# Will this change to a Trainium2 kernel pass its check?

The kernel runs 3 model parts in a row (tinystar, lstm, stablelm) on the 8 cores of one Trainium2 chip. It is written with Tile and Bass and kept as a source tree under src/, which a build step joins into one file. The check builds it, runs it in the instruction-level simulator with the race detector on, and compares the outputs with a reference. The source before the change passes.

## The change

~~~diff
--- a/src/common/core.py
+++ b/src/common/core.py
@@ -18,4 +18,8 @@
         bank, ones = self.arena.bank(role, [P, 4, P], F32, turn=turn), self.consts.ones[:]
         for _ in range(n):
             self.nc.tensor.matmul(bank[:], ones, ones.unsqueeze(1).to_broadcast([P, 4, P]), start=True, stop=True)
+    def warm_on(self, moving, n, role):
+        bank = self.arena.bank(role, [P, 512], F32)
+        for _ in range(n):
+            self.nc.tensor.matmul(bank[:], self.consts.ones[:], moving, start=True, stop=True)
 
--- a/src/common/exchange.py
+++ b/src/common/exchange.py
@@ -4,14 +4,15 @@
 from src.common.types import CORES, GROUP
 class Gather:
     def __init__(self, core, outs, stream=None):
-        self.outs = outs
-        self.manager = core.tc.collective(replica_groups=GROUP, shared_outs=outs, sems=len(outs), stream=stream)
+        self.outs, self.local_inc = outs, core.nc.gpsimd.remote_dma_broadcast_local_sem_inc
+        self.manager = core.tc.collective(replica_groups=GROUP, shared_outs=outs, sems=2 * len(outs), stream=stream)
         self.collective = self.manager.__enter__()
     def send(self, parts, pattern, sizes=None):
         cc, sent = self.collective, []
-        for recv, out, mine in zip(cc.sems, self.outs, parts):
-            inc = cc.remote_dma_broadcast_einops(out, mine, remote_sem=recv, repeat=pattern, sizes=sizes)
-            sent.append((recv, inc, out))
+        for recv, local, out, mine in zip(cc.sems[::2], cc.sems[1::2], self.outs, parts):
+            form = dict(repeat=pattern, sizes=sizes, local_sem=local)
+            sent.append((recv, cc.remote_dma_broadcast_einops(out, mine, remote_sem=recv, **form), out))
+            cc.wait_inc(local, self.local_inc, acquire_for_writing=[mine])
         marks = [cc.wait_inc(recv, inc, acquire=[out]) for recv, inc, out in sent]
         self.manager.__exit__(None, None, None)
         return marks
--- a/src/loads.py
+++ b/src/loads.py
@@ -18,6 +18,6 @@
         Gate("xt"), sq,
         Gate("state0"), sk,
         Gate("state1"), sv, so,
-        Gate("rows1"), *values,
+        Gate("rows"), *values,
     ]
 
--- a/src/lstm/layer.py
+++ b/src/lstm/layer.py
@@ -1,6 +1,6 @@
 from src.common.types import BF16, P
 from src.lstm.config import SEQS, STEPS
-from src.lstm.output import BATCHES, EARLY, early_rows, order_inputs, own_inputs, project_rows, send_rows, store_early_rows, store_rows
+from src.lstm.output import BATCHES, EARLY, order_inputs, own_inputs, project_rows, send_rows, share_rows, store_early_rows, store_rows
 from src.lstm.state import turn_state
 from src.lstm.step import Gates, NextState
 def run(core, loaded, xt, out, between):
@@ -9,10 +9,10 @@
     stream = core.stream
     w_in, w_back, w_o = stream.get("w_in"), stream.get("w_back"), stream.get("lstm_o")
     x_mine, raws = own_inputs(core, xt)
-    late = core.arena.tile("y1_mine", [SEQS, STEPS - EARLY, P], BF16, at=512, name="y1_mine_late")
+    mine_rows = core.arena.tile("y1_mine", [SEQS, STEPS, P], BF16, name="y1_mine")
     gates = Gates(core, 0)
     gates.drive(xt, w_in)
-    early, sent = [], []
+    early, sent = None, []
     for t in range(STEPS):
         gates.recur(state, w_back)
         cell, mine = gates.close(cell)
@@ -22,20 +22,19 @@
             gates.drive(xt, w_in)
         if t == 1:
             order_inputs(core, x_mine, raws)
-        if 0 < t <= EARLY:
-            early.append(early_rows(core, t - 1, x_mine, before, w_o))
-        elif t > EARLY:
-            project_rows(core, t - 1, x_mine, before, w_o, late[:, t - 1 - EARLY, :])
+        if t:
+            project_rows(core, t - 1, x_mine, before, w_o, mine_rows[:, t - 1, :])
+        if t == EARLY:
+            early = share_rows(core, mine_rows[:, 0:EARLY, :])
         between(t, early)
         if t in BATCHES:
-            sent.append((BATCHES[t], send_rows(core, BATCHES[t], late[:, BATCHES[t] - EARLY : t - EARLY, :])))
+            sent.append((BATCHES[t], send_rows(core, BATCHES[t], mine_rows[:, BATCHES[t] : t, :])))
         if t + 1 < STEPS:
             following = NextState(core, t + 1)
         if t == EARLY + 1:
-            for step, rows in enumerate(early):
-                store_early_rows(core, step, rows, out)
-    project_rows(core, STEPS - 1, x_mine, state, w_o, late[:, STEPS - 1 - EARLY, :])
+            store_early_rows(core, early, out)
+    project_rows(core, STEPS - 1, x_mine, state, w_o, mine_rows[:, STEPS - 1, :])
     first = BATCHES[STEPS]
-    sent.append((first, send_rows(core, first, late[:, first - EARLY :, :])))
+    sent.append((first, send_rows(core, first, mine_rows[:, first:, :])))
     return lambda: [store_rows(core, first, rows, out) for first, rows in sent]
 
--- a/src/lstm/output.py
+++ b/src/lstm/output.py
@@ -26,16 +26,17 @@
     for k in range(KT):
         nc.tensor.matmul(bank[:], state[:, k, :], w_o[:, k, :], start=False, stop=k == KT - 1)
     nc.vector.tensor_copy(out, bank[:])
-def early_rows(core, t, x_mine, state, w_o):
-    rows = core.arena.tile("y1", [SEQS, 8, P], BF16, at=2048 * t, name=f"y1_{t}")
-    exchange = Gather(core, [rows[:]], "rows")
-    mine = core.arena.tile("y1_mine", [SEQS, P], BF16, at=256 * t, name=f"y1_mine{t}")
-    project_rows(core, t, x_mine, state, w_o, mine[:])
-    (mark,) = exchange.send([mine[:]], "R (c j) u -> S (j c) R u", sizes={"c": 8})
-    core.stream.open(f"rows{t}", mark)
+def share_rows(core, mine):
+    rows = core.arena.tile("y1", [SEQS, 8, EARLY, P], BF16, name="y1_early")
+    exchange = Gather(core, [rows[:].rearrange("s r t u -> s r (t u)")], "rows")
+    flat = mine.rearrange("s t u -> s (t u)")
+    (mark,) = exchange.send([flat], "R (c j) f -> S (j c) R f", sizes={"c": 8})
+    core.stream.open("rows", mark)
     return rows
-def store_early_rows(core, t, rows, out):
-    core.nc.sync.dma_start(out=out[SEQS * t : SEQS * (t + 1), :], in_=rows[:].rearrange("s r u -> s (r u)"))
+def store_early_rows(core, rows, out):
+    for t in range(EARLY):
+        step = out[SEQS * t : SEQS * (t + 1), :].rearrange("s (r u) -> s r u", u=P)
+        core.nc.sync.dma_start(out=step, in_=rows[:, :, t, :])
 def send_rows(core, first, mine):
     n = mine.shape[1]
     rows = core.nc.dram_tensor(f"y1_from{first}", [SEQS * n, 8 * P], BF16)
--- a/src/lstm/state.py
+++ b/src/lstm/state.py
@@ -23,5 +23,6 @@
     turned = arena.bank("odd", [P, SEQS], BF16, name="c0_bank")
     nc.tensor.transpose(turned[:], c0[:], eye[0:SEQS, 0:SEQS])
     nc.vector.tensor_copy(cell[:], turned[:])
+    core.warm(8, "rows")
     return state, cell
 
--- a/src/schedule.py
+++ b/src/schedule.py
@@ -1,5 +1,6 @@
 from contextlib import ExitStack
 from src.common.core import Core
+from src.common.types import ACT
 from src.common.stream import Stream
 from src.common.vectors import Columns, Rows
 from src.loads import bulk
@@ -12,7 +13,7 @@
 from src.tinystar import handover
 from src.tinystar import layer as tinystar
 from src.tinystar import weights as tinystar_weights
-BUDGET = (2.3, 2.3, 5, 6, 6, 6, 6, 6)
+BUDGET = (1.2, 1.2, 7, 6, 6, 6, 6, 6)
 def run(tc, ins, outs):
     with ExitStack() as stack:
         core = Core(stack, tc)
@@ -38,15 +39,16 @@
         y0 = handover.round_output(core, x)
         handover.send_input(core, y0, handover_exchange)
         keys.role = "late"
-        keys.turn_groups(1)
+        core.nc.scalar.preload_act_table(ACT.Exp)
+        keys.turn_groups(2)
         core.spare.add(keys.task())
         sent = []
         def between(t, rows):
             if t == 2:
-                core.spare.add(stablelm.task(core, keys, angles, rows[0], rows[1], outs[2]))
+                core.spare.add(stablelm.task(core, keys, angles, rows, outs[2]))
             core.spare.fill(BUDGET[t])
             if t < 2:
-                core.warm(6, "odd")
+                core.warm(8, "odd")
             if t == 2:
                 sent.append(handover.send_output(core, y0))
             if t == 4:
--- a/src/stablelm/layer.py
+++ b/src/stablelm/layer.py
@@ -3,13 +3,14 @@
 from src.stablelm.config import MINE
 from src.stablelm.output import output, own_rows
 from src.stablelm.weights import cast_angles
-def task(core, keys, angles, first, second, out):
+def task(core, keys, angles, rows, out):
     arena, nc = core.arena, core.nc
-    x = project.take_rows(core, first, second)
+    angles = cast_angles(core, angles)
+    x = project.take_rows(core, rows)
     h = project.normed(core, x)
     yield 5.0
     bank = yield from project.queries_keys_values(core, h)
-    qk = project.rotated(core, bank, cast_angles(core, angles))
+    qk = project.rotated(core, bank, angles)
     v_new = arena.tile("v_new", [P, MINE], BF16, name="v_new")
     nc.vector.tensor_copy(v_new[:], bank[:, 2, :])
     new = project.new_scores(core, qk)
--- a/src/stablelm/project.py
+++ b/src/stablelm/project.py
@@ -2,10 +2,11 @@
 from src.common.norm import normalize
 from src.common.types import ACT, ALU, BF16, F32, P, X
 from src.stablelm.config import BLOCKS, EPS, HEAD, HEADS, MINE, ROTARY, SEQS, UNIQUE
-def take_rows(core, first, second):
+def take_rows(core, rows):
     x = core.arena.tile("sx", [P, UNIQUE], BF16, name="sx")
-    core.nc.gpsimd.tensor_copy(x[0:96, :], first[:].rearrange("s r u -> s (r u)"))
-    core.nc.vector.tensor_copy(x[96:P, :], second[0:32, :, :].rearrange("s r u -> s (r u)"))
+    core.nc.scalar.copy(x[96:P, :].rearrange("s (r u) -> s r u", r=8), rows[0:32, :, 1, :])
+    core.nc.vector.tensor_copy(x[0:96, :].rearrange("s (r u) -> s r u", r=8), rows[:, :, 0, :])
+    core.warm_on(x[:, 0:512], 8, "odd")
     return x
 def normed(core, x):
     arena, nc = core.arena, core.nc
~~~

## Review

The diff renames the gate rows1 to rows, fuses the y1_mine tiles into one and the y1 tiles into one, and adds matmuls on the banks of roles rows and odd. This grep asks where the roles y1, y1_mine, sx, rows and odd are placed or named in src/, and which code opens or waits on a gate.

~~~text
$ grep -rnE '"(y1|y1_mine|sx|rows|odd|late)"|y1_mine|Gate\(|\.open\(|def (bank|tile|open|warm)|Gather\(|warm\(' src
src/main.py:18:def tile_stack_tinystar_lstm_stablelm_kernel(tc, ins, outs):
src/tinystar/handover.py:11:def open_handover(core):
src/tinystar/handover.py:16:    return tiles, Gather(core, [t[:].rearrange("p r k m -> p r (k m)") for t in tiles])
src/tinystar/handover.py:28:    core.stream.open("xt", marks[1])
src/tinystar/layer.py:27:    core.warm(16, "wide")
src/tinystar/layer.py:30:        exchange = Gather(core, [every[:]])
src/tinystar/layer.py:43:            core.warm(3, "total")
src/tinystar/layer.py:46:            core.warm(4, "total")
src/tinystar/project.py:28:    core.stream.open(f"kv{i}", mark)
src/tinystar/attend.py:10:    def bank(self, role, shape, dtype, name):
src/tinystar/attend.py:92:        self.core.warm(4, "total", turn=order[0] + 1)
src/schedule.py:27:        core.rows = Rows(core, "rows", tinystar_weights.row_vectors(ins), core.nc.scalar)
src/schedule.py:40:        keys.role = "late"
src/schedule.py:49:                core.warm(6, "odd")
src/common/arena.py:8:    def tile(self, spot, shape, dtype, at=0, name=None):
src/common/arena.py:14:    def bank(self, role, shape, dtype, turn=0, name=None):
src/common/core.py:17:    def warm(self, n, role, turn=0):
src/common/stream.py:17:    def open(self, name, mark):
src/common/consts.py:46:def tile_split():
src/common/plan.py:44:    ("rows", 9728),
src/common/plan.py:56:    ("y1_mine", 2048),
src/common/plan.py:57:    ("y1", 4096),
src/common/plan.py:61:    ("sx", 2048),
src/common/plan.py:106:    "rows": (4, 1, 1),
src/common/plan.py:107:    "late": (5, 1, 2),
src/common/plan.py:109:    "odd": (7, 1, 1),
src/lstm/step.py:50:        self.exchange = Gather(core, [self.tile[:]], "state")
src/lstm/step.py:53:        self.core.stream.open(f"state{self.t}", mark)
src/lstm/output.py:23:    bank = core.arena.bank("rows", [SEQS, P], F32, name=f"y1_{t}_bank")
src/lstm/output.py:30:    rows = core.arena.tile("y1", [SEQS, 8, P], BF16, at=2048 * t, name=f"y1_{t}")
src/lstm/output.py:31:    exchange = Gather(core, [rows[:]], "rows")
src/lstm/output.py:32:    mine = core.arena.tile("y1_mine", [SEQS, P], BF16, at=256 * t, name=f"y1_mine{t}")
src/lstm/output.py:35:    core.stream.open(f"rows{t}", mark)
src/lstm/layer.py:12:    late = core.arena.tile("y1_mine", [SEQS, STEPS - EARLY, P], BF16, at=512, name="y1_mine_late")
src/lstm/state.py:16:        bank = arena.bank("late", [P, KT // 2, SEQS], BF16, turn=half, name=f"h0_bank{half}")
src/lstm/state.py:23:    turned = arena.bank("odd", [P, SEQS], BF16, name="c0_bank")
src/loads.py:15:        Gate("kv0"), o0, *up0[:2], *keys[0:2], *up0[2:], *down0[:2], kv1, *down0[2:], keys[2], q1, *keys[3:5], o1, up1[0],
src/loads.py:16:        Gate("kv1"), *keys[5:8], up1[1], *keys[8:10], *up1[2:], keys[10], *down1[:2], keys[11], down1[2], *keys[12:16], down1[3],
src/loads.py:18:        Gate("xt"), sq,
src/loads.py:19:        Gate("state0"), sk,
(52 lines in all)
~~~

The grep showed the roles in src/common/plan.py (rows, late and odd at lines 106 to 109, y1_mine, y1 and sx at lines 56 to 61) and the gate's opener at src/common/stream.py line 17. This read of plan.py asks which bytes and banks these names hold and how large their slots are.

~~~text
$ cat -n src/common/plan.py | sed -n '36,115p'
36	    ("x", 3072),
37	    ("xn", 1536),
38	    ("h", 1536),
39	    ("kv_all", 2048),
40	    ("pt", 3072),
41	    ("mix", 1536),
42	    ("mixed", 768),
43	    ("hid", 6144),
44	    ("rows", 9728),
45	    ("wkv", 1536),
46	])
47	_share("const_raw", "hid")
48	_share("kv", "mixed")
49	_share("x_first", "mix")
50	_share("gains_rows", "x")
51	_share("y0t", "hid")
52	_late = _lay(_work, [
53	    ("xt", 9216),
54	    ("x_mine", 1536),
55	    ("step", 3456),
56	    ("y1_mine", 2048),
57	    ("y1", 4096),
58	    ("y0", 1536),
59	    ("values", 8192),
60	    ("y1_spare", 2560),
61	    ("sx", 2048),
62	    ("query_blocks", 2048),
63	    ("v_new", 512),
64	    ("scores", 2048),
65	    ("top", 256),
66	    ("spread_max", 512),
67	])
68	_share("x_raw", "query_blocks")
69	_share("y2_mine", "v_new")
70	_share("smix", "spread_max")
71	LATE_WEIGHTS = {"sk": 0, "sv": 8192, "w_in": 36864, "w_back": 45056, "lstm_o": 53248, "so": 55296, "sq": 63488}
72	_gap = _ring + 16384
73	_lay(_gap, [
74	    ("sxn", 2048),
75	    ("sh", 4096),
76	    ("qk", 2048),
77	    ("turning", 1024),
78	    ("product", 1024),
79	    ("sq", 512),
80	    ("angles_cast", 64),
81	], _gap + 20480)
82	_lay(_gap, [
83	    ("shifted", 2048),
84	    ("weight_blocks", 4096),
85	    ("new_diagonal", 1024),
86	    ("srec", 2048),
87	    ("smix_half", 2048),
88	    ("sx_mine", 512),
89	    ("smix_all", 4096),
90	    ("y2", 4096),
91	], _gap + 20480)
92	def values_spot(group):
93	    if group < 2:
94	        return "values", 4096 * group
95	    if group < 4:
96	        return "ring", LATE_WEIGHTS["sq"] + 4096 * (group - 2)
97	    return ("ring", 4096 * (group - 4)) if group < 8 else ("keys", 4096 * (group - 8))
98	BANKS = {
99	    "wide": (0, 2, 2),
100	    "queries": (0, 1, 2),
101	    "turn_keys": (2, 1, 2),
102	    "narrow": (4, 1, 2),
103	    "total": (6, 1, 2),
104	    "up": (4, 1, 4),
105	    "gates": (0, 1, 4),
106	    "rows": (4, 1, 1),
107	    "late": (5, 1, 2),
108	    "qkv": (5, 2, 1),
109	    "odd": (7, 1, 1),
110	}
~~~

Plan.py gave y1_mine 2048 bytes, y1 4096, sx 2048, angles_cast a slot inside the ring, rows bank 4, late 5 to 6, odd 7. Following Stream.open from the grep, this read of stream.py asks how the gate name rows reaches the loads and what the stream's queue order blocks.

~~~text
$ cat -n src/common/stream.py | sed -n '1,60p'
1	from src.common.order import SYNC
2	from src.common.plan import SLOT, SLOTS
3	from src.common.types import BF16
4	SEMAPHORES = 12
5	RUN, SHORT_RUN = 1536, 256
6	class Load:
7	    def __init__(self, name, shape, parts, spot=None, at=0, run=RUN):
8	        self.name, self.shape, self.parts, self.spot, self.at, self.run = name, shape, parts, spot, at, run
9	class Gate:
10	    def __init__(self, name):
11	        self.name = name
12	class Stream:
13	    def __init__(self, core, items):
14	        self.core, self.items, self.next, self.slot, self.count = core, list(items), 0, 0, 0
15	        self.landed = [core.tc.alloc_semaphore(f"landed{i}") for i in range(SEMAPHORES)]
16	        self.tiles, self.marks, self.gate = {}, {}, None
17	    def open(self, name, mark):
18	        self.marks[name] = mark
19	    def start(self, name):
20	        while name not in self.tiles:
21	            self._step()
22	    def run_ahead(self, count):
23	        for _ in range(count):
24	            if self.next == len(self.items) or (isinstance(self.items[self.next], Gate) and self.items[self.next].name not in self.marks):
25	                return
26	            self._step()
27	    def get(self, name, ahead=4):
28	        self.start(name)
29	        self.run_ahead(ahead)
30	        return self.tiles[name]
31	    def _step(self):
32	        item, core = self.items[self.next], self.core
33	        self.next += 1
34	        if isinstance(item, Gate):
35	            self.gate = self.marks[item.name]
36	            return
37	        if item.spot is None:
38	            spot, at = "ring", self.slot % SLOTS * SLOT
39	            self.slot += 1
40	        else:
41	            spot, at = item.spot, item.at
42	        tile = core.arena.tile(spot, item.shape, BF16, at=at, name=f"w_{item.name}")
43	        landed = self.landed[self.count % SEMAPHORES]
44	        self.count += 1
45	        done = {(landed, 16 * len(item.parts)): [tile[:]]}
46	        with core.tc.tile_critical(name=f"load_{item.name}", done=done) as section:
47	            for pick, source in item.parts:
48	                core.nc.sync.dma_start(out=pick(tile), in_=source, max_dma_last_dim=item.run).then_inc(landed, 16)
49	        if self.gate is not None:
50	            core.tc.add_manual_dep(section, self.gate.ins.name, SYNC, reason="bulk loads wait for the exchange")
51	        self.tiles[item.name] = tile
52	def whole(tile):
53	    return tile[:]
~~~

Plan.py gave the slots, not the order of their use. From the hunk on src/schedule.py, this read asks when BUDGET, keys.turn_groups, warm, the spare tasks and the between function run against the handover exchange and the LSTM.

~~~text
$ cat -n src/schedule.py | sed -n '14,75p'
14	from src.tinystar import weights as tinystar_weights
15	BUDGET = (2.3, 2.3, 5, 6, 6, 6, 6, 6)
16	def run(tc, ins, outs):
17	    with ExitStack() as stack:
18	        core = Core(stack, tc)
19	        stack.enter_context(tc.manual_schedule())
20	        x = tinystar.load_tokens(core, ins)
21	        core.stream = Stream(core, bulk(core, ins))
22	        core.stream.start("q0")
23	        core.load_consts()
24	        core.consts.load("eye")
25	        core.gains = Columns(core, "gains", 6, tinystar_weights.column_vectors(ins), core.nc.scalar)
26	        core.consts.cast("eye")
27	        core.rows = Rows(core, "rows", tinystar_weights.row_vectors(ins), core.nc.scalar)
28	        core.consts.load("step", "spread", "split")
29	        late = []
30	        def load_rest():
31	            core.stable_gains = Columns(core, "stable_gains", 8, stablelm_weights.column_vectors(ins), core.nc.gpsimd)
32	            rows = lstm_weights.row_vectors(ins, core.pid) + stablelm_weights.row_vectors(ins)
33	            core.rows_late = Rows(core, "rows_late", rows, core.nc.gpsimd)
34	            late.extend([lstm_state.load_state(core, ins), stablelm_weights.load_angles(core, ins)])
35	        keys = Keys(core, "turn_keys")
36	        x, (xt, handover_exchange) = tinystar.run(core, x, load_rest, keys.turn_groups)
37	        loaded, angles = late
38	        y0 = handover.round_output(core, x)
39	        handover.send_input(core, y0, handover_exchange)
40	        keys.role = "late"
41	        keys.turn_groups(1)
42	        core.spare.add(keys.task())
43	        sent = []
44	        def between(t, rows):
45	            if t == 2:
46	                core.spare.add(stablelm.task(core, keys, angles, rows[0], rows[1], outs[2]))
47	            core.spare.fill(BUDGET[t])
48	            if t < 2:
49	                core.warm(6, "odd")
50	            if t == 2:
51	                sent.append(handover.send_output(core, y0))
52	            if t == 4:
53	                handover.store_output(core, sent[0], outs[0])
54	        store_rest = lstm.run(core, loaded, xt, outs[1], between)
55	        store_rest()
56	        core.spare.finish()
~~~

stream.py showed that a load waits for the mark of its gate at line 50, and schedule.py that rows was indexed at t equal to 2. The exchange hunk adds a local semaphore and a wait_inc with acquire_for_writing. This grep asks where lib/ defines these.

~~~text
$ grep -rnE 'remote_dma_broadcast_local_sem_inc|remote_dma_broadcast_einops|acquire_for_writing|def wait_inc|def collective\(|class .*Collective|local_sem' lib/concourse
(library or docs, not printed)
~~~

The lib grep pointed to lib/concourse/tile_rust.pyi lines 672 and 828 and open_sends.py line 654, which concern sends with a local semaphore, and did not show wait_inc of the Tile collective. From the Gather hits at src/lstm/step.py lines 50 to 53, this read asks what a step sends, and what its state gates wait for.

~~~text
$ cat -n src/lstm/step.py | sed -n '1,60p'
1	from src.common.exchange import Gather
2	from src.common.types import ACT, ALU, BF16, F32, P
3	from src.lstm.config import KT, SEQS
4	I, F, G, O = range(4)
5	def inputs(xt, t, k):
6	    part, t = (xt[0], t) if t < 2 else (xt[1], t - 2)
7	    return part[:, :, k % 6, 12 * t : 12 * (t + 1)]
8	class Gates:
9	    def __init__(self, core, t):
10	        self.core, self.t = core, t
11	        turn = 2 * (t % 2)
12	        self.banks = [core.arena.bank("gates", [P, 2, SEQS], F32, turn=turn + j, name=f"gates{t}{j}") for j in range(2)]
13	    def part(self, gate):
14	        return self.banks[gate // 2][:, gate % 2, :]
15	    def matmul(self, gate, lhsT, rhs, start=False, stop=False):
16	        self.core.nc.tensor.matmul(self.part(gate), lhsT, rhs, start=start, stop=stop, skip_group_check=True)
17	    def drive(self, xt, w_in):
18	        core = self.core
19	        ones = core.consts.ones[0:1, 0:SEQS]
20	        for gate in range(4):
21	            self.matmul(gate, core.rows_late.at("gates", P * gate, P), ones, start=gate % 2 == 0)
22	            for k in range(KT):
23	                self.matmul(gate, w_in[:, k, gate, :], inputs(xt, self.t, k))
24	    def recur(self, state, w_back):
25	        for gate in range(4):
26	            for k in range(KT):
27	                self.matmul(gate, w_back[:, k, gate, :], state[:, k, :], stop=k == KT - 1)
28	    def close(self, cell):
29	        core, nc, t = self.core, self.core.nc, self.t
30	        temp = lambda name, i, n=1: core.arena.tile("step", [P, n, SEQS], F32, at=384 * i, name=f"{name}{t}")
31	        half, g, o = temp("half", 0, 2), temp("g", 2), temp("o", 3)
32	        kept, added, twice, bent, opened = (temp(name, 4 + i) for i, name in enumerate(("kept", "added", "twice", "bent", "opened")))
33	        nc.scalar.activation(half[:], self.banks[0][:], ACT.Tanh, scale=0.5)
34	        nc.vector.scalar_tensor_tensor(kept[:, 0, :], half[:, F, :], 1.0, cell[:], ALU.add, ALU.mult)
35	        nc.scalar.activation(g[:, 0, :], self.part(G), ACT.Tanh)
36	        nc.vector.scalar_tensor_tensor(added[:, 0, :], half[:, I, :], 1.0, g[:, 0, :], ALU.add, ALU.mult)
37	        nc.scalar.activation(o[:, 0, :], self.part(O), ACT.Tanh, scale=0.5)
38	        nc.vector.tensor_tensor(twice[:], kept[:], added[:], ALU.add)
39	        nc.scalar.activation(bent[:], twice[:], ACT.Tanh, scale=0.5)
40	        nc.vector.tensor_scalar(opened[:], o[:], 0.5, 0.5, ALU.mult, ALU.add)
41	        mine = core.arena.tile("state_mine", [P, SEQS], BF16, at=192 * (t % 2), name=f"mine{t}")
42	        nc.vector.tensor_tensor(mine[:], opened[:, 0, :], bent[:, 0, :], ALU.mult)
43	        after = core.arena.tile("cell", [P, SEQS], F32, at=384 * ((t + 1) % 2), name=f"cell{t + 1}")
44	        nc.vector.tensor_scalar(after[:], twice[:, 0, :], 0.5, None, ALU.mult)
45	        return after, mine
46	class NextState:
47	    def __init__(self, core, t):
48	        self.core, self.t = core, t
49	        self.tile = core.arena.tile("state", [P, KT, SEQS], BF16, at=1536 * ((t + 1) % 2), name=f"state{t + 1}")
50	        self.exchange = Gather(core, [self.tile[:]], "state")
51	    def share(self, mine):
52	        (mark,) = self.exchange.send([mine[:]], "R p f -> S p R f")
53	        self.core.stream.open(f"state{self.t}", mark)
54	        return self.tile
~~~

The lib grep pointed to lib/concourse/tile_rust.pyi line 828, about sends with a local semaphore. This read asks what the lines there say of such a send.

~~~text
$ cat -n lib/concourse/tile_rust.pyi | sed -n '785,860p'
(library or docs, not printed)
~~~

step.py showed that NextState opens its Gather on the stream named state, lines 46 to 54; of sends with a local semaphore the stub lines said that neither strict_bb_all_engine_barrier nor a Sync add_manual_dep holds until they have ended. The schedule hunk changes turn_groups and BUDGET. This grep asks where keys, spare, values, bank claims and stream gets are defined.

~~~text
$ grep -rnE 'class (Keys|Spare|Arena)|def (turn_groups|task|fill|finish|add|values|keys|cast_angles|load_angles)|\.bank\(|stream\.(get|start|run_ahead)|yield|EARLY =|BATCHES =|cast_angles' src
src/tinystar/handover.py:19:    bank = arena.bank("narrow", [P, KT, TOKENS], BF16, turn=0, name="y0t_bank")
src/tinystar/layer.py:41:            core.stream.start("up01")
src/tinystar/project.py:17:def keys_and_values(core, i, h, every, exchange):
src/tinystar/project.py:19:    w = core.stream.get(f"kv{i}")
src/tinystar/project.py:20:    bank = arena.bank("total", [P, 2 * HEAD], F32, name=f"kv{i}_bank")
src/tinystar/project.py:31:    w = core.stream.get(f"q{i}")
src/tinystar/project.py:32:    banks = [arena.bank("wide", [P, 3, TOKENS], F32, turn=j, name=f"q{i}_bank{j}") for j in range(2)]
src/tinystar/attend.py:13:        return self.core.arena.bank(role, shape, dtype, turn=turn, name=f"{name}_{self.i}")
src/tinystar/attend.py:18:            bank = self.bank("narrow", [HEAD, 4, P], BF16, f"kt{half}")
src/tinystar/attend.py:34:        bank = self.bank("wide", [P, 8, P], F32, f"s{b}{t}")
src/tinystar/attend.py:44:        turned = self.bank("narrow", [TILES, P], BF16, f"maxt{b}")
src/tinystar/attend.py:53:        bank = self.bank("narrow", [P, ROWS], F32, f"t{b}{j}")
src/tinystar/attend.py:64:            self.total[b] = core.arena.bank("total", [P, TILES, HEAD + 1], F32, turn=len(self.total), name=f"o{self.i}{b}")
src/tinystar/attend.py:80:        bank = self.bank("narrow", [HEAD, TILES, P], BF16, f"mixt{b}")
src/tinystar/residual.py:5:def add_projected(core, x, lhs, rhs, n, bias, tag):
src/tinystar/residual.py:8:        bank = core.arena.bank("queries", [P, WIDTH // 2], F32, turn=turn, name=f"{tag}_bank{turn}")
src/tinystar/residual.py:12:    w = core.stream.get(f"o{i}")
src/tinystar/residual.py:19:        bank = arena.bank("up", [P, PER_BANK, TOKENS], F32, turn=first // PER_BANK, name=f"up{i}{first}_bank")
src/tinystar/residual.py:21:            w = core.stream.get(f"up{i}{j // KT}")
src/tinystar/residual.py:29:    weights = [core.stream.get(f"down{i}{j}") for j in range(HIDDEN // WIDTH)]
src/schedule.py:22:        core.stream.start("q0")
src/common/transpose.py:7:    banks = [core.arena.bank(role, [P, half, rows], BF16, turn=turn + i, name=f"{name}_bank{i}") for i in range(2)]
src/common/arena.py:2:class Arena:
src/common/core.py:18:        bank, ones = self.arena.bank(role, [P, 4, P], F32, turn=turn), self.consts.ones[:]
src/common/plan.py:92:def values_spot(group):
src/common/vectors.py:13:        bank = core.arena.bank(role, [P, self.blocks, n], BF16, name=f"{self.spot}_bank")
src/common/tasks.py:4:    def add(self, task):
src/common/tasks.py:6:    def fill(self, budget):
src/common/tasks.py:13:    def finish(self, task=None):
src/lstm/step.py:12:        self.banks = [core.arena.bank("gates", [P, 2, SEQS], F32, turn=turn + j, name=f"gates{t}{j}") for j in range(2)]
src/lstm/output.py:5:EARLY = 2
src/lstm/output.py:6:BATCHES = {5: 2, 7: 5, 8: 7}
src/lstm/output.py:23:    bank = core.arena.bank("rows", [SEQS, P], F32, name=f"y1_{t}_bank")
src/lstm/layer.py:10:    w_in, w_back, w_o = stream.get("w_in"), stream.get("w_back"), stream.get("lstm_o")
src/lstm/state.py:16:        bank = arena.bank("late", [P, KT // 2, SEQS], BF16, turn=half, name=f"h0_bank{half}")
src/lstm/state.py:23:    turned = arena.bank("odd", [P, SEQS], BF16, name="c0_bank")
src/stablelm/output.py:15:    w = core.stream.get("so")
src/stablelm/output.py:16:    bank = arena.bank("late", [P, MINE], F32, name="y2_bank")
src/stablelm/layer.py:5:from src.stablelm.weights import cast_angles
src/stablelm/layer.py:6:def task(core, keys, angles, first, second, out):
(69 lines in all)
~~~

The exchange hunk doubles the number of semaphores of tc.collective. The earlier lib grep pointed to integration.py line 7088, not to the class. This grep asks where TileCollectiveContext, its wait_inc and its semaphore rules are stated.

~~~text
$ grep -rnE 'class TileCollectiveContext|def wait_inc|acquire_for_writing|shared_outs: |class CollectiveGuard|stream: (int|str|Hashable)' lib/concourse/tile_collective.py
grep: lib/concourse/tile_collective.py: No such file or directory
~~~

The last lib path did not exist, so TileCollectiveContext stayed unshown; the src grep showed EARLY equal to 2 but was cut before the keys. In the exchange hunk the local wait is for one fixed increment. This grep asks what the library states of local_sem counts, their number of increments and their waits.

~~~text
$ grep -rnE '(#|""").*(local_sem|sends? with|wait_inc|acquire_for_writing)|def remote_dma_broadcast_local_sem_inc|^ +remote_dma_broadcast_local_sem_inc' lib/concourse
(library or docs, not printed)
~~~

The library lines showed that a class constant states what a broadcast adds to local_sem, not whether one send adds it once; that hazard is open. The earlier src grep was cut before the keys. From turn_groups and BUDGET, this grep asks where stablelm yields, claims banks and pulls loads.

~~~text
$ grep -rnE 'class Keys|groups|self\.role|yield|stream\.(get|start|run)|arena\.bank|"angles|cast_angles|keys\.(finish|task|tiles|done)|spare\.' src/stablelm
src/stablelm/output.py:15:    w = core.stream.get("so")
src/stablelm/output.py:16:    bank = arena.bank("late", [P, MINE], F32, name="y2_bank")
src/stablelm/layer.py:5:from src.stablelm.weights import cast_angles
src/stablelm/layer.py:10:    yield 5.0
src/stablelm/layer.py:11:    bank = yield from project.queries_keys_values(core, h)
src/stablelm/layer.py:12:    qk = project.rotated(core, bank, cast_angles(core, angles))
src/stablelm/layer.py:18:    yield 4.0
src/stablelm/layer.py:19:    s = yield from attend.scores(core, keys, queries)
src/stablelm/layer.py:24:    yield 6.0
src/stablelm/layer.py:25:    mix = yield from attend.mixed(core, weights, diagonal, v_new)
src/stablelm/project.py:16:    banks = [arena.bank("late", [P, BLOCKS // 2, SEQS], BF16, turn=j, name=f"sh_bank{j}") for j in range(2)]
src/stablelm/project.py:30:    bank = core.arena.bank("qkv", [P, 3, MINE], F32, name="sqkv_bank")
src/stablelm/project.py:33:        w = core.stream.get(f"s{name}")
src/stablelm/project.py:36:        yield 2.1
src/stablelm/project.py:68:    bank = arena.bank("odd", [P, 2, SEQS], BF16, name="sq_bank")
src/stablelm/weights.py:16:    raw = core.arena.tile("angles", [P, 2, ROTARY], BF16, name="angles_raw")
src/stablelm/weights.py:20:def cast_angles(core, raw):
src/stablelm/weights.py:21:    out = core.arena.tile("angles_cast", [P, 2, ROTARY], F32, name="angles")
src/stablelm/cache.py:14:class Keys:
src/stablelm/cache.py:16:        self.core, self.tiles, self.role = core, [], role
src/stablelm/cache.py:19:        tile = core.stream.get(f"keys{g}", ahead=1)
src/stablelm/cache.py:22:            bank = core.arena.bank(self.role, [P, 4, 2, P], BF16, turn=half, name=f"keys_bank{g}{half}")
src/stablelm/cache.py:28:            yield 0.6
src/stablelm/cache.py:29:    def turn_groups(self, n, engines="VS"):
src/stablelm/cache.py:35:            yield from self.turn()
src/stablelm/attend.py:10:        bank = arena.bank("late", [P, CHUNK, 2, 2, HEADS], F32, turn=first // CHUNK, name=f"scores{first}")
src/stablelm/attend.py:14:                stationary = keys.tiles[b // GROUP_SEQS][:, b % GROUP_SEQS, a, :]
src/stablelm/attend.py:18:                yield 0.9
src/stablelm/attend.py:27:    turned = arena.bank("odd", [P, HEADS, 32], BF16, name="top_turned")
src/stablelm/attend.py:36:    back = arena.bank("late", [P, SEQS], BF16, name="top_back")
src/stablelm/attend.py:67:    total = arena.bank("odd", [P, SEQS, HEADS], F32, name="stotal")
src/stablelm/attend.py:78:        mix = arena.bank("late", [P, 64, 2, HEADS], F32, turn=half, name=f"smix{half}")
src/stablelm/attend.py:80:            tile = core.stream.get(f"values{b // GROUP_SEQS}", ahead=1)
src/stablelm/attend.py:85:                yield 0.9
~~~

The grep showed stablelm/cache.py line 19 pulling keys with ahead=1 and project.py line 33 pulling weights; banks late, qkv and odd are claimed there. From turn_groups, BUDGET and ones in the diff, this grep asks how many groups turn, how fill counts, when state gates open and what type ones has.

~~~text
$ grep -rnE '"ones"|self\.ones|ones = |turn_groups\(|turn_groups,|turn_keys\(|turn\(\)|engines|budget|spent|\.share\(|for name in|"w_in"|\*values|values = |GROUPS =|GROUP_SEQS =|len\(self\.tiles\)|remote_dma' src
src/tinystar/layer.py:45:            turn_keys(1, "VS")
src/tinystar/layer.py:52:        turn_keys(2, "SS")
src/tinystar/layer.py:54:        feed_forward(core, i, x, h, lambda: turn_keys(1, "VV"), 2 * i)
src/tinystar/layer.py:57:        turn_keys(2, "SS")
src/tinystar/project.py:22:    ones = core.consts.ones[0:1, 0:TOKENS]
src/tinystar/project.py:34:    ones = core.consts.ones[0:1, 0:TOKENS]
src/tinystar/residual.py:6:    nc, ones = core.nc, core.consts.ones[0:1, 0:TOKENS]
src/schedule.py:41:        keys.turn_groups(1)
src/common/core.py:18:        bank, ones = self.arena.bank(role, [P, 4, P], F32, turn=turn), self.consts.ones[:]
src/common/consts.py:18:        self.ones = arena.tile("consts", [P, P], BF16, at=ONES_AT, name="ones")
src/common/consts.py:19:        nc.gpsimd.memset(self.ones[:], 1.0)
src/common/consts.py:30:        for name in names:
src/common/consts.py:34:        for name in names:
src/common/plan.py:71:LATE_WEIGHTS = {"sk": 0, "sv": 8192, "w_in": 36864, "w_back": 45056, "lstm_o": 53248, "so": 55296, "sq": 63488}
src/common/exchange.py:13:            inc = cc.remote_dma_broadcast_einops(out, mine, remote_sem=recv, repeat=pattern, sizes=sizes)
src/common/exchange.py:37:            cc.remote_dma(slot(rank), mine, remote_sem=recv, local_sem=sent, **route)
src/common/tasks.py:6:    def fill(self, budget):
src/common/tasks.py:7:        while budget > 0 and self.tasks:
src/common/tasks.py:12:                budget -= cost
src/lstm/step.py:19:        ones = core.consts.ones[0:1, 0:SEQS]
src/lstm/layer.py:10:    w_in, w_back, w_o = stream.get("w_in"), stream.get("w_back"), stream.get("lstm_o")
src/lstm/layer.py:19:        before, state = state, following.share(mine)
src/lstm/weights.py:13:        Load("w_in", [P, KT, 4, P], gate_blocks(ins["lstm_w_in"], pid), "ring", at["w_in"]),
src/build.py:189:    for name in ["src.main", *LOADED]:
src/build.py:193:    for name in order:
src/loads.py:8:    values = [cache.value_load(ins, g) for g in range(16)]
src/loads.py:21:        Gate("rows1"), *values,
src/stablelm/config.py:11:GROUP_SEQS = 8
src/stablelm/config.py:12:GROUPS = SEQS // GROUP_SEQS
src/stablelm/project.py:31:    ones = core.consts.ones[0:1, 0:SEQS]
src/stablelm/cache.py:13:    return Load(f"values{g}", [P, GROUP_SEQS, 2, P], [(flat, group(ins["stablelm_v_past"], g))], *values_spot(g))
src/stablelm/cache.py:17:    def turn(self, engines="VS"):
src/stablelm/cache.py:18:        core, nc, g = self.core, self.core.nc, len(self.tiles)
src/stablelm/cache.py:26:            copy = nc.vector.tensor_copy if engines[half] == "V" else nc.scalar.copy
src/stablelm/cache.py:29:    def turn_groups(self, n, engines="VS"):
src/stablelm/cache.py:31:            for _ in self.turn(engines):
src/stablelm/cache.py:34:        while len(self.tiles) < GROUPS:
src/stablelm/cache.py:35:            yield from self.turn()
src/stablelm/attend.py:68:    ones = core.consts.ones[:]
~~~

The last grep showed ones is BF16 at consts.py line 18, fill loops while budget is positive at tasks.py line 7, and state gates open through share at layer.py line 19. It did not show how many groups the tinystar layers leave. The local count, the semaphore supply and the arena's handling of replaced tiles stay open. Does the check on the changed kernel confirm the forecast?

## Verdict

1. Memory: y1_early takes the y1 slot (plan.py 57, 4096 bytes) and y1_mine its own (line 56, 2048 bytes). The old tiles at 2048*t and the late tile at 512 filled the same slots, and angles_cast keeps its slot (line 80).
2. Banks: the added warm matmuls use rows (bank 4) and odd (bank 7), plan.py 106 and 109. The late and qkv roles lie on banks 5 and 6. In stablelm, odd is claimed after take_rows (project.py 68, attend.py 27 and 67). ones is BF16 (consts.py 18), so warm_on likely meets no type conflict with sx.
3. Gate: rows1 opened at t=2; rows now opens at t=EARLY=2 (output.py 5), still ahead of between. The name matches in loads.py, and stream.py 49-50 still ties loads to the receive mark.
4. Read-ahead: keys pull one item each (cache.py 19). Turning one more group before the LSTM likely moves a pull earlier. The handling of replaced tiles in the arena was not read, so this is open.
5. Semaphores, the heaviest risk: each send now raises a local semaphore, and a wait_inc announces one fixed increment of it. bass_core_rust.pyi 161-162 calls it what a hostgen broadcast adds; whether einops makes one broadcast, and whether the doubled supply suffices, was not read. Open, but likely sound.
6. Receive waits keep their acquire, and mine gains a write acquire, so the early rows are likely ordered. The change likely passes.

Forecast: passes.

## The check

~~~text
tile_stack_tinystar_lstm_stablelm.py: 36 modules, 1344 lines
Relative error of output 0 in the simulator: 4.516e-03
Relative error of output 1 in the simulator: 4.788e-03
Relative error of output 2 in the simulator: 5.883e-03
1 passed
~~~

## What the pass rests on

The changed kernel passed, which confirms the forecast. The changed send in src/common/exchange.py holds the new local wait. This read asks what its exact lines are.

~~~text
$ cat -n src/common/exchange.py | sed -n '1,50p'
1	from concourse import mybir
2	from concourse.libnrt import ArmIdentity, PhysicalAddress, logical_to_physical_core_id
3	from concourse.replica_groups import get_dma_mask_from_physical
4	from src.common.types import CORES, GROUP
5	class Gather:
6	    def __init__(self, core, outs, stream=None):
7	        self.outs, self.local_inc = outs, core.nc.gpsimd.remote_dma_broadcast_local_sem_inc
8	        self.manager = core.tc.collective(replica_groups=GROUP, shared_outs=outs, sems=2 * len(outs), stream=stream)
9	        self.collective = self.manager.__enter__()
10	    def send(self, parts, pattern, sizes=None):
11	        cc, sent = self.collective, []
12	        for recv, local, out, mine in zip(cc.sems[::2], cc.sems[1::2], self.outs, parts):
13	            form = dict(repeat=pattern, sizes=sizes, local_sem=local)
14	            sent.append((recv, cc.remote_dma_broadcast_einops(out, mine, remote_sem=recv, **form), out))
15	            cc.wait_inc(local, self.local_inc, acquire_for_writing=[mine])
16	        marks = [cc.wait_inc(recv, inc, acquire=[out]) for recv, inc, out in sent]
17	        self.manager.__exit__(None, None, None)
18	        return marks
19	def route_to_first(arm):
20	    rank = arm.logical % CORES
21	    phys = logical_to_physical_core_id(arm.logical - rank, arm.node_id_4)
22	    first = PhysicalAddress.from_phys(phys, arm.node_id_4)
23	    return rank, first.pnc, first.rid, get_dma_mask_from_physical(arm.pa.phys, first.phys)
24	def arriving_on_first():
25	    sums = {}
26	    for k in range(128):
27	        rank, _, _, mask = route_to_first(arm := ArmIdentity(k, n=128))
28	        sums.setdefault(arm.logical - rank, []).append(bin(mask).count("1"))
29	    (total,) = {sum(counts) for counts in sums.values()}
30	    return total
31	def send_to_first(core, out, slot, mine):
32	    tc, ties_none = core.tc, dict(stream="first", alternate_barrier_sems=True)
33	    with tc.collective(replica_groups=GROUP, shared_outs=[out], sems=2, **ties_none) as cc:
34	        recv, sent = cc.sems
35	        for arm in tc.SwitchCoreId([mybir.EngineType.Pool], n=128):
36	            rank, pid, routing_id, mask = route_to_first(arm)
37	            route = dict(pid=pid, routing_id=routing_id, dma_engine_mask=mask)
38	            cc.remote_dma(slot(rank), mine, remote_sem=recv, local_sem=sent, **route)
39	            cc.wait_inc(sent, bin(mask).count("1"), acquire_for_writing=[mine])
40	            if rank == 0:
41	                cc.wait_inc(recv, arriving_on_first(), acquire=[out])
42	def store_on_first(core, engine, out, source):
43	    engine.dma_start(out=out, in_=source, cond=core.pid < 1)
~~~

The earlier lib grep pointed to lib/concourse/tile.py lines 402 and 700 for wait_inc. This grep asks what tile.py states of a send whose local semaphore is not waited for, and of acquire_for_writing.

~~~text
$ grep -rnE 'def wait_inc|acquire_for_writing|local_sem|never waited|not waited|no wait_inc|without a wait|raise .*(wait|sem)' lib/concourse/tile.py
(library or docs, not printed)
~~~

exchange.py line 15 holds the local wait, which names mine in acquire_for_writing; the grep pointed to wait_inc at tile.py line 727. This read asks what the wait holds back, whether naming sources is demanded at the build, and what follows where a source is not named.

~~~text
$ cat -n lib/concourse/tile.py | sed -n '727,806p'
(library or docs, not printed)
~~~

The earlier grep pointed to lines 629 to 680 of tile.py, the rules of a local semaphore. This read asks whether one broadcast adds the constant once, and what is demanded for its slot before the end of the block.

~~~text
$ cat -n lib/concourse/tile.py | sed -n '626,682p'
(library or docs, not printed)
~~~

tile.py lines 636 to 651 tell that Tile tracks no completion of such a send, that a broadcast adds the constant, and that the kernel is to announce this with the sources named, which Tile does not check. plan.py lines 48 and 49 let tiles share bytes. This grep asks which sent tile is overwritten through kv, mixed, mix or x_first.

~~~text
$ grep -rnE '"(kv|mixed|mix|x_first|kv_all|y0|smix_half|shifted|y2_mine|state_mine|y0t|v_new|_mine)"|\.send\(|_share\(' src
src/tinystar/handover.py:7:    y0 = core.arena.tile("y0", [P, WIDTH], BF16, name="y0")
src/tinystar/handover.py:23:        packed = arena.tile("y0t", [P, KT, hi - lo], BF16, at=at, name=f"y0t{i}")
src/tinystar/handover.py:27:    marks = exchange.send(parts, "R p f -> S p R f")
src/tinystar/layer.py:10:    raw = core.arena.tile("x_first", [P, WIDTH], BF16, name="x_first")
src/tinystar/layer.py:29:        every = core.arena.tile("kv_all", [P, 8, 2 * HEAD], BF16, name=f"kv_all{i}")
src/tinystar/project.py:25:    mine = arena.tile("kv", [P, 2 * HEAD], BF16, name=f"kv{i}")
src/tinystar/project.py:27:    (mark,) = exchange.send([mine[:]], "R (j m) f -> S (R m) j f", sizes={"m": 16})
src/tinystar/attend.py:7:        self.mix = core.arena.tile("mix", [P, PAIRS, TOKENS], BF16, name=f"mix{i}")
src/tinystar/attend.py:75:        mixed = self.mixed[b] = core.arena.tile("mixed", [P, TILES, HEAD], BF16, at=384 * place, name=f"mixed{self.i}{b}")
src/common/plan.py:13:def _share(name, owner):
src/common/plan.py:25:    ("state_mine", 384),
src/common/plan.py:39:    ("kv_all", 2048),
src/common/plan.py:41:    ("mix", 1536),
src/common/plan.py:42:    ("mixed", 768),
src/common/plan.py:47:_share("const_raw", "hid")
src/common/plan.py:48:_share("kv", "mixed")
src/common/plan.py:49:_share("x_first", "mix")
src/common/plan.py:50:_share("gains_rows", "x")
src/common/plan.py:51:_share("y0t", "hid")
src/common/plan.py:58:    ("y0", 1536),
src/common/plan.py:63:    ("v_new", 512),
src/common/plan.py:68:_share("x_raw", "query_blocks")
src/common/plan.py:69:_share("y2_mine", "v_new")
src/common/plan.py:70:_share("smix", "spread_max")
src/common/plan.py:83:    ("shifted", 2048),
src/common/plan.py:87:    ("smix_half", 2048),
src/lstm/step.py:41:        mine = core.arena.tile("state_mine", [P, SEQS], BF16, at=192 * (t % 2), name=f"mine{t}")
src/lstm/step.py:52:        (mark,) = self.exchange.send([mine[:]], "R p f -> S p R f")
src/lstm/output.py:33:    (mark,) = exchange.send([flat], "R (c j) f -> S (j c) R f", sizes={"c": 8})
src/stablelm/output.py:14:    exchange.send([mix[:].rearrange("p i b -> p (i b)")], "R p f -> S p R f")
src/stablelm/output.py:18:    mine = arena.tile("y2_mine", [P, MINE], BF16, name="y2_mine")
src/stablelm/layer.py:14:    v_new = arena.tile("v_new", [P, MINE], BF16, name="v_new")
src/stablelm/attend.py:47:    shifted = arena.tile("shifted", [P, SEQS, 4], F32, name="shifted")
src/stablelm/attend.py:88:        second = arena.tile("smix_half", [HEAD, 64, HEADS], F32, at=1024 * half, name=f"smix_half{half}")
~~~

The grep showed a reuse: tinystar/project.py lines 25 to 27 send kv, whose bytes plan.py line 48 shares with mixed, placed again at attend.py line 75. The tile state_mine also returns to its slot after two steps, step.py line 41. This patch keeps announcement and count but names out in place of mine. Does the race detector then report an overwritten source, and of which tile?

The local wait at exchange.py line 15 holds later writes of a sent buffer until the broadcast has read it. Tile tracks no completion of a send with a local semaphore: a dependent takes over the waits of the send itself, and on Pool's queue it also comes after the send's issue (tile.py lines 636 to 640). With out named in place of mine, the announcement and its count stay, but writers of the source bytes lose the wait. The mixed tile (attend.py line 75), placed over kv (plan.py line 48), is then likely written without an order behind the read of kv, unless a later ready signal orders it.

~~~diff
--- a/src/common/exchange.py
+++ b/src/common/exchange.py
@@ -12,7 +12,7 @@
         for recv, local, out, mine in zip(cc.sems[::2], cc.sems[1::2], self.outs, parts):
             form = dict(repeat=pattern, sizes=sizes, local_sem=local)
             sent.append((recv, cc.remote_dma_broadcast_einops(out, mine, remote_sem=recv, **form), out))
-            cc.wait_inc(local, self.local_inc, acquire_for_writing=[mine])
+            cc.wait_inc(local, self.local_inc, acquire_for_writing=[out])
         marks = [cc.wait_inc(recv, inc, acquire=[out]) for recv, inc, out in sent]
         self.manager.__exit__(None, None, None)
         return marks
~~~

The kernel should build and the run should end in a data race from the race detector, likely between the broadcast's read of kv and a later write of mixed over the same bytes.

~~~text
tile_stack_tinystar_lstm_stablelm.py: 36 modules, 1344 lines
Relative error of output 0 in the simulator: 4.516e-03
Relative error of output 1 in the simulator: 4.788e-03
Relative error of output 2 in the simulator: 5.883e-03
1 passed
~~~

The run passed with out named, so it did not show a data race; the receive wait at line 16 acquires out, so it likely inherited the hold, or a later ready signal ordered the writers. The count of line 15 remains: tile.py lines 646 to 648 give one constant per broadcast. This patch announces one increment more. Does the run stall on a semaphore wait?

The count at exchange.py line 15 is a total that this core's later writers of mine and the ready signal of the next collective on that slot or with its token wait for (tile.py lines 737 to 762). The change relies on each send adding the class constant once. With one increment more announced, no send supplies the rest, so the first such waiter should never proceed, and the cores that depend on its signal should likely stop too.

~~~diff
--- a/src/common/exchange.py
+++ b/src/common/exchange.py
@@ -12,7 +12,7 @@
         for recv, local, out, mine in zip(cc.sems[::2], cc.sems[1::2], self.outs, parts):
             form = dict(repeat=pattern, sizes=sizes, local_sem=local)
             sent.append((recv, cc.remote_dma_broadcast_einops(out, mine, remote_sem=recv, **form), out))
-            cc.wait_inc(local, self.local_inc, acquire_for_writing=[mine])
+            cc.wait_inc(local, self.local_inc + 1, acquire_for_writing=[mine])
         marks = [cc.wait_inc(recv, inc, acquire=[out]) for recv, inc, out in sent]
         self.manager.__exit__(None, None, None)
         return marks
~~~

The kernel should build, and the run on 8 cores should then deadlock, with a message that names semaphores waited for; the waiter is likely a writer over a sent tile or a ready signal on Pool.

~~~text
tile_stack_tinystar_lstm_stablelm.py: 36 modules, 1344 lines
E   concourse.bass_interp.DeadlockException: Deadlock detected!
Core 2 deadlocked waiting for Sem129 (DVE_88), sem=30 is_ge 50 in I-705
Core 2 deadlocked waiting for Sem114 (collective_1_88), sem=16 is_ge 17 in I-10630
Core 2 deadlocked waiting for Sem129 (DVE_88), sem=30 is_ge 31 in I-6225
Core 2 deadlocked waiting for Sem124 (PE_88), sem=134 is_ge 140 in I-441
Core 2 deadlocked waiting for Sem124 (PE_88), sem=134 is_ge 240 in I-739
(cores stuck: [0, 1, 2, 3, 4, 5, 6, 7]; every core's waits and its program are in check.log)
1 failed
~~~

## Why

In src/common/exchange.py each broadcast of a Gather send gets a local semaphore, and line 15 announces `remote_dma_broadcast_local_sem_inc` on it. With that total the changed kernel passed. With `self.local_inc + 1`, the only line altered, the run deadlocked: core 2 waited for Sem114 (collective_1_88), which stood at 16 where 17 was asked. This bears out the count; no run isolates what the gate, the banks or `y1_early` contribute to the pass.

The first try slipped in expecting the write of `mixed` over `kv` to stand unordered unless line 15 named `mine`: with `out` named, the check still passed. No run isolated what ordered that write.

Where these runs announced a local total for a Gather send, the broadcast's own increment held and one above it deadlocked.

Read before the verdict: src/common/plan.py:36-115, src/common/stream.py:1-60, src/schedule.py:14-75, src/lstm/step.py:1-60, lib/concourse/tile_rust.pyi:785-860.
